# Will this change to a Trainium2 kernel pass its check?

The kernel runs 3 model parts in a row (tinystar, lstm, stablelm) on the 8 cores of one Trainium2 chip. It is written with Tile and Bass and kept as a source tree under src/, which a build step joins into one file. The check builds it, runs it in the instruction-level simulator with the race detector on, and compares the outputs with a reference. The source before the change passes.

## The change

~~~diff
--- a/src/common/exchange.py
+++ b/src/common/exchange.py
@@ -1,9 +1,9 @@
-from src.common.types import GROUP
+from concourse import mybir
+from concourse.libnrt import PhysicalAddress, logical_to_physical_core_id
+from concourse.replica_groups import get_dma_mask_from_physical
+from src.common.types import CORES, GROUP
 def gather(tc, out, mine, pattern, sizes=None, stream=None):
-    with tc.collective(replica_groups=GROUP, shared_outs=[out], sems=1, stream=stream) as cc:
-        (recv,) = cc.sems
-        inc = cc.remote_dma_broadcast_einops(out, mine, remote_sem=recv, repeat=pattern, sizes=sizes)
-        return cc.wait_inc(recv, inc, acquire=[out])
+    return gather_parts(tc, [(out, mine)], pattern, sizes, stream)[0]
 def gather_parts(tc, parts, pattern, sizes=None, stream=None):
     outs = [out for out, _ in parts]
     with tc.collective(replica_groups=GROUP, shared_outs=outs, sems=len(parts), stream=stream) as cc:
@@ -11,4 +11,24 @@
         for recv, (out, mine) in zip(cc.sems, parts):
             sent.append((recv, cc.remote_dma_broadcast_einops(out, mine, remote_sem=recv, repeat=pattern, sizes=sizes), out))
         return [cc.wait_inc(recv, inc, acquire=[out]) for recv, inc, out in sent]
+def route_to_first(arm):
+    rank = arm.logical % CORES
+    phys = logical_to_physical_core_id(arm.logical - rank, arm.node_id_4)
+    first = PhysicalAddress.from_phys(phys, arm.node_id_4)
+    return rank, first.pnc, first.rid, get_dma_mask_from_physical(arm.pa.phys, first.phys)
+def send_to_first(core, out, slot, mine, stream):
+    tc = core.tc
+    with tc.collective(replica_groups=GROUP, shared_outs=[out], sems=1, stream=stream) as cc:
+        (recv,) = cc.sems
+        total = {}
+        for arm in tc.SwitchCoreId([mybir.EngineType.Pool], n=128):
+            rank, pid, routing_id, mask = route_to_first(arm)
+            total.setdefault(arm.logical - rank, {})[rank] = bin(mask).count("1")
+            cc.remote_dma(slot(rank), mine, remote_sem=recv, pid=pid, routing_id=routing_id, dma_engine_mask=mask)
+        (arrived,) = {sum(engines.values()) for engines in total.values()}
+        for arm in tc.SwitchCoreId([mybir.EngineType.Pool], n=128):
+            if arm.logical % CORES == 0:
+                cc.wait_inc(recv, arrived, acquire=[out])
+def store_on_first(core, engine, out, source):
+    engine.dma_start(out=out, in_=source, cond=core.pid < 1)
 
--- a/src/tinystar/handover.py
+++ b/src/tinystar/handover.py
@@ -1,4 +1,4 @@
-from src.common.exchange import gather, gather_parts
+from src.common.exchange import gather_parts, send_to_first, store_on_first
 from src.common.types import BF16, P
 from src.tinystar.config import KT, TOKENS, WIDTH
 FIRST = 32
@@ -26,6 +26,7 @@
     return [out for out, _ in parts]
 def store_output(core, y0, out):
     rows = core.arena.tile("outputs", [P, 8, WIDTH], BF16, name="y0_all")
-    gather(core.tc, rows[:], y0[:], "R m d -> S m R d", stream="outputs")
-    core.nc.sync.dma_start(out=out[:, :].rearrange("(m c) d -> m (c d)", c=8), in_=rows[:].rearrange("m c d -> m (c d)"))
+    send_to_first(core, rows[:], lambda rank: rows[:, rank, :], y0[:], "outputs")
+    target = out[:, :].rearrange("(m c) d -> m (c d)", c=8)
+    store_on_first(core, core.nc.sync, target, rows[:].rearrange("m c d -> m (c d)"))
 
~~~

## Review

The change replaces the broadcast of y0 to every core by a send to the first core and a conditional store. Which lines of src/ use gather, the collective, SwitchCoreId, store_output or the stream named outputs?

~~~text
$ grep -rnE 'gather\(|gather_parts|collective\(|SwitchCoreId|store_output|"outputs"|stream=|cond=|\.pid' src
src/tinystar/handover.py:1:from src.common.exchange import gather, gather_parts
src/tinystar/handover.py:24:    marks = gather_parts(core.tc, flat, "R p f -> S p R f")
src/tinystar/handover.py:27:def store_output(core, y0, out):
src/tinystar/handover.py:28:    rows = core.arena.tile("outputs", [P, 8, WIDTH], BF16, name="y0_all")
src/tinystar/handover.py:29:    gather(core.tc, rows[:], y0[:], "R m d -> S m R d", stream="outputs")
src/tinystar/layer.py:10:    core.nc.sync.dma_start(out=raw[:], in_=rows[bass.ds(core.pid, 1), :, :].squeeze(0))
src/tinystar/project.py:27:    mark = gather(core.tc, every[:], mine[:], "R (j m) f -> S (R m) j f", sizes={"m": 16})
src/schedule.py:37:            late = lstm_weights.row_vectors(ins, core.pid) + stablelm_weights.row_vectors(ins)
src/schedule.py:49:        store_input = lambda: handover.store_output(core, y0, outs[0])
src/common/core.py:9:        self.pid = tc.nc.partition_id()
src/common/consts.py:12:            ("step", step[bass.ds(core.pid, 1), :, :].squeeze(0)),
src/common/plan.py:59:    ("outputs", 12288),
src/common/exchange.py:2:def gather(tc, out, mine, pattern, sizes=None, stream=None):
src/common/exchange.py:3:    with tc.collective(replica_groups=GROUP, shared_outs=[out], sems=1, stream=stream) as cc:
src/common/exchange.py:7:def gather_parts(tc, parts, pattern, sizes=None, stream=None):
src/common/exchange.py:9:    with tc.collective(replica_groups=GROUP, shared_outs=outs, sems=len(parts), stream=stream) as cc:
src/lstm/step.py:48:    mark = gather(core.tc, state[:], mine[:], "R p f -> S p R f", stream="state")
src/lstm/output.py:12:        core.nc.scalar.dma_start(out=raw[:], in_=part[:, :, bass.ds(core.pid % 6, 1), :].squeeze(2))
src/lstm/output.py:30:    gather(core.tc, rows[:], mine[:], "R (c j) u -> S (j c) R u", sizes={"c": 8}, stream="rows")
src/lstm/output.py:35:    rows = core.arena.tile("outputs", [SEQS, 8, n, P], BF16, name="y1_late")
src/lstm/output.py:38:    gather(core.tc, flat, mine, "R (c j) f -> S (j c) R f", sizes={"c": 8}, stream="outputs")
src/lstm/state.py:9:    mine = ins["lstm_c0"][:, :].rearrange("(j c) (b u) -> b c j u", c=8, u=P)[bass.ds(core.pid, 1)].squeeze(0)
src/loads.py:9:    w_in, w_back, lstm_o = lstm.loads(ins, core.pid)
src/stablelm/output.py:8:    core.nc.sync.dma_start(out=own[:], in_=x[:, bass.ds((core.pid % 4) * MINE, MINE)])
src/stablelm/output.py:14:    gather(core.tc, every[:].rearrange("p r i b -> p r (i b)"), flat, "R p f -> S p R f", stream="rows")
src/stablelm/output.py:21:    gather(core.tc, rows[:], mine[:], "R p f -> S p R f", stream="rows")
~~~

That result showed gather with stream outputs in handover.py line 29 and lstm/output.py line 38, both taking arena slot outputs of 12288 in plan.py line 59; store_output is called from schedule.py line 49. In what order does the schedule run the two uses?

~~~text
$ cat -n src/schedule.py | sed -n '1,75p'
1	from contextlib import ExitStack
2	from concourse import mybir
3	from src.common.core import Core
4	from src.common.stream import Stream
5	from src.common.vectors import Columns, Rows
6	from src.loads import bulk
7	from src.lstm import layer as lstm
8	from src.lstm import state as lstm_state
9	from src.lstm import weights as lstm_weights
10	from src.stablelm import layer as stablelm
11	from src.stablelm import weights as stablelm_weights
12	from src.stablelm.cache import Keys
13	from src.tinystar import handover
14	from src.tinystar import layer as tinystar
15	from src.tinystar import weights as tinystar_weights
16	BY_HAND = {mybir.EngineType.PE, mybir.EngineType.Activation, mybir.EngineType.DVE}
17	BUDGET = (4, 4, 5, 6, 6, 6, 6, 6)
18	def run(tc, ins, outs):
19	    with ExitStack() as stack:
20	        core = Core(stack, tc)
21	        stack.enter_context(tc.manual_schedule(engines=BY_HAND))
22	        x = tinystar.load_tokens(core, ins)
23	        core.stream = Stream(core, bulk(core, ins))
24	        core.stream.start("q0")
25	        core.load_consts()
26	        core.consts.load("eye")
27	        core.gains = Columns(core, "gains", tinystar_weights.gain_vectors(ins, ("g_a", "b_a")), core.nc.scalar)
28	        core.consts.cast("eye")
29	        core.gains.cast()
30	        core.rows = Rows(core, "rows", tinystar_weights.row_vectors(ins, ("b_k", "b_v", "b_q")), core.nc.scalar)
31	        core.consts.load("step", "spread", "split")
32	        loaded = []
33	        def load_rest():
34	            late = tinystar_weights.gain_vectors(ins, ("g_m", "b_m")) + tinystar_weights.hidden_bias(ins)
35	            core.gains_late = Columns(core, "gains_late", late + stablelm_weights.gain_vectors(ins), core.nc.sync)
36	            core.rows_tiny = Rows(core, "rows_tiny", tinystar_weights.row_vectors(ins, ("b_o", "b_down")), core.nc.sync)
37	            late = lstm_weights.row_vectors(ins, core.pid) + stablelm_weights.row_vectors(ins)
38	            core.rows_late = Rows(core, "rows_late", late, core.nc.sync)
39	            loaded.extend(lstm_state.load_state(core, ins))
40	        keys = Keys(core, "turn_keys")
41	        x = tinystar.run(core, x, load_rest, keys.turn_groups)
42	        y0 = handover.round_output(core, x)
43	        xt = handover.send_input(core, y0)
44	        keys.turn_groups(2)
45	        keys.role = "late"
46	        core.spare.add(keys.task())
47	        def start_stablelm(first, second):
48	            core.spare.add(stablelm.task(core, keys, ins, first, second, outs[2]))
49	        store_input = lambda: handover.store_output(core, y0, outs[0])
50	        lstm.run(core, loaded, xt, outs[1], start_stablelm, store_input, lambda t: BUDGET[t])
51	        core.spare.finish()
~~~

The first result showed lstm/output.py lines 35 and 38 using the same slot outputs and the same stream. What does that file do with the slot and what does it read afterwards?

~~~text
$ cat -n src/lstm/output.py | sed -n '1,50p'
1	from concourse import bass
2	from src.common.exchange import gather
3	from src.common.types import BF16, F32, P
4	from src.lstm.config import KT, SEQS, STEPS
5	EARLY = 2
6	def own_inputs(core, xt):
7	    mine = core.arena.tile("x_mine", [P, STEPS, SEQS], BF16, name="x_mine")
8	    at = first = 0
9	    for part in xt:
10	        n = part.shape[-1] // 12
11	        raw = core.arena.tile("x_raw", [P, 8, 12 * n], BF16, at=at, name=f"x_raw{first}")
12	        core.nc.scalar.dma_start(out=raw[:], in_=part[:, :, bass.ds(core.pid % 6, 1), :].squeeze(2))
13	        for t in range(n):
14	            out = mine[:, first + t, :].rearrange("p (c j) -> p c j", c=8)
15	            core.nc.gpsimd.tensor_copy(out, raw[:, :, 12 * t : 12 * (t + 1)])
16	        at, first = at + 192 * n, first + n
17	    return mine
18	def project_rows(core, t, x_mine, state, w_o, out):
19	    nc = core.nc
20	    bank = core.arena.bank("rows", [SEQS, P], F32, name=f"y1_{t}_bank")
21	    nc.tensor.matmul(bank[:], x_mine[:, t, :], core.consts.eye[:], start=True, stop=False)
22	    nc.tensor.matmul(bank[:], core.consts.ones[0:1, 0:SEQS], core.rows_late.at("lstm_b_o", 0, P), start=False, stop=False)
23	    for k in range(KT):
24	        nc.tensor.matmul(bank[:], state[:, k, :], w_o[:, k, :], start=False, stop=k == KT - 1)
25	    nc.vector.tensor_copy(out, bank[:])
26	def early_rows(core, t, x_mine, state, w_o, out):
27	    mine = core.arena.tile("y1_mine", [SEQS, P], BF16, at=256 * t, name=f"y1_mine{t}")
28	    project_rows(core, t, x_mine, state, w_o, mine[:])
29	    rows = core.arena.tile("y1", [SEQS, 8, P], BF16, at=2048 * t, name=f"y1_{t}")
30	    gather(core.tc, rows[:], mine[:], "R (c j) u -> S (j c) R u", sizes={"c": 8}, stream="rows")
31	    core.nc.sync.dma_start(out=out[SEQS * t : SEQS * (t + 1), :], in_=rows[:].rearrange("s r u -> s (r u)"))
32	    return rows
33	def late_rows(core, mine, out):
34	    n = STEPS - EARLY
35	    rows = core.arena.tile("outputs", [SEQS, 8, n, P], BF16, name="y1_late")
36	    flat = rows[:].rearrange("s r t u -> s r (t u)")
37	    mine = mine[:].rearrange("s t u -> s (t u)")
38	    gather(core.tc, flat, mine, "R (c j) f -> S (j c) R f", sizes={"c": 8}, stream="outputs")
39	    for t in range(n):
40	        step = out[SEQS * (EARLY + t) : SEQS * (EARLY + t + 1), :].rearrange("s (r u) -> s r u", u=P)
41	        core.nc.sync.dma_start(out=step, in_=rows[:, :, t, :])
~~~

The first result showed no SwitchCoreId in src/. Where in the tile library are the collective, the SwitchCoreId and wait_inc defined?

~~~text
$ grep -rnE 'def (collective|SwitchCoreId|switch_core_id|remote_dma|wait_inc|remote_dma_broadcast_einops|_collective\w*|\w*shared_outs\w*)\(' lib/concourse
(library or docs, not printed)
~~~

The search pointed to tile.py: wait_inc at line 727, remote_dma at 1108, collective at 2266, allocation at 2324, release at 2559 and SwitchCoreId at 2623. Which accesses wait for the arrivals of a wait_inc?

~~~text
$ cat -n lib/concourse/tile.py | sed -n '727,806p'
(library or docs, not printed)
~~~

The wait_inc text showed that arms may announce different totals, that a dependent behind the join takes the largest one while other arms are padded to it, and that later accesses by this core to the acquired buffers wait for the arrivals. It does not say what releases the source of a send without local_sem. What do Tile's remote_dma rules say of the source's release and of local_sem?

~~~text
$ cat -n lib/concourse/tile.py | sed -n '1108,1187p'
(library or docs, not printed)
~~~

The remote_dma rules showed that Tile assigns the completion semaphore which releases the source, unless local_sem names one. The hazards now open: outputs being rewritten before the store has read it, and a later collective's ready signal. The allocation at line 2324 is where the ready signal waits are likely set. What does the ready signal wait for, and which slots and stream does it use?

~~~text
$ cat -n lib/concourse/tile.py | sed -n '2346,2425p'
(library or docs, not printed)
~~~

The text at tile.py lines 2363 to 2369 asks for alternating barrier semaphores when a body does not tie every core to every other. The new body ties the cores to the first core alone, so a further hazard is a later ready signal on stream outputs counted at an earlier barrier. How are the signal and its waits built?

~~~text
$ cat -n lib/concourse/tile.py | sed -n '2425,2504p'
(library or docs, not printed)
~~~

The signal at tile.py lines 2482 to 2492 releases the shared tiles and is given the slots whose announced arrivals it waits for. The hazard of an early ready signal on stream outputs is still open. Which places in lib/concourse check that a barrier's increments cannot be confused with those of a later barrier?

~~~text
$ grep -rnE 'semaphore race|alternate_barrier|_barrier_sets|before its own|next ready signal|signal(s|led)? again|barrier.*(ambiguous|unordered|overtake)' lib/concourse
(library or docs, not printed)
~~~

The search pointed to tile.py lines 619 to 623, the class text on what ties a collective to the next one. What does the class text require of a body whose cores await nothing?

~~~text
$ cat -n lib/concourse/tile.py | sed -n '590,668p'
(library or docs, not printed)
~~~

Lines 618 to 623 of tile.py hold the next signal on the same groups, stream and alternate_barrier_sems behind the core's own receives, and the other cores receive nothing here, so the early-signal hazard stays open. The schedule passes store_input to the LSTM layer's run. At which step does it run there, and which step gathers follow it before late_rows?

~~~text
$ cat -n src/lstm/layer.py | sed -n '1,33p'
1	from src.common.types import BF16, P
2	from src.lstm.config import SEQS, STEPS
3	from src.lstm.output import EARLY, early_rows, late_rows, own_inputs, project_rows
4	from src.lstm.state import turn_state
5	from src.lstm.step import Gates, share_state
6	def run(core, loaded, xt, out, on_rows, store_input, budget):
7	    state, cell = turn_state(core, *loaded)
8	    stream = core.stream
9	    w_in, w_back, w_o = stream.get("w_in"), stream.get("w_back"), stream.get("lstm_o")
10	    x_mine = own_inputs(core, xt)
11	    late = core.arena.tile("y1_mine", [SEQS, STEPS - EARLY, P], BF16, at=512, name="y1_mine_late")
12	    gates = Gates(core, 0)
13	    gates.drive(xt, w_in)
14	    early, before = [], None
15	    for t in range(STEPS):
16	        gates.recur(state, w_back)
17	        cell, mine = gates.close(cell)
18	        before, state = state, share_state(core, t, mine)
19	        if t + 1 < STEPS:
20	            gates = Gates(core, t + 1)
21	            gates.drive(xt, w_in)
22	        if 0 < t <= EARLY:
23	            early.append(early_rows(core, t - 1, x_mine, before, w_o, out))
24	        elif t > EARLY:
25	            project_rows(core, t - 1, x_mine, before, w_o, late[:, t - 1 - EARLY, :])
26	        if t == EARLY:
27	            on_rows(*early)
28	        core.spare.fill(budget(t))
29	        if t == EARLY:
30	            store_input()
31	    project_rows(core, STEPS - 1, x_mine, state, w_o, late[:, STEPS - 1 - EARLY, :])
32	    late_rows(core, late, out)
~~~

Lines 15 to 32 of layer.py place store_input at t equal to EARLY (2), with the share_state gathers of the later steps before late_rows. The early-signal hazard stays open for late_rows. tile.py lines 2559 and 2623 were named earlier as the release and SwitchCoreId. Does the closing of the collective add any tie between cores, or refuse a wait in one arm?

~~~text
$ cat -n lib/concourse/tile.py | sed -n '2559,2638p'
(library or docs, not printed)
~~~

Lines 2567 to 2573 of tile.py refuse a body marked as one in which some cores skip the wait for its entry barrier, unless its path as a whole waits; the message speaks of a tc.Switch by partition id with the wait in some arms alone. They add no closing tie between the cores. The early signal on stream outputs stays open in its order and weighs most; the compared cores also stay open. Does the changed kernel show a semaphore race?

## Verdict

1. The change replaces the gather of y0 to every core by a send to the first core; that core alone announces arrivals, and the store has cond core.pid < 1.
2. Source y0: remote_dma lines 1119-1123 give the send a completion semaphore that releases it.
3. Slot outputs: the ready signal at tile.py 2482-2492 releases the shared tiles. By wait_inc lines 756-760 the join pads the other arms, so the store likely still waits.
4. Cores 1 to 7 no longer write outs[0]. Lines read did not show whether the check compares those copies: open, wrong values possible.
5. Heaviest: before, each core waited for all arrivals before its next signal on this stream (tile.py 618-623). Now cores 1 to 7 receive nothing, and 2567-2573 add no closing tie between the cores. late_rows (output.py 38) uses stream outputs and the same barrier semaphores. send_to_first opens without alternate_barrier_sems, which 2363-2367 ask for where the transfers leave some pair of a group's cores untied. The high-priority signal of late_rows can count at another core's earlier barrier. The share_state gathers of layer.py 15-18 may order it, but no line read proves that. It likely fires.

Forecast: semaphore race.

## The check

~~~text
tile_stack_tinystar_lstm_stablelm.py: 36 modules, 1305 lines
E   concourse.bass_interp.WorkerRaceCondition: Worker process crashed during simulation: 1 (exit code 1), 2 (exit code 1), 3 (exit code 1), 4 (exit code 1), 5 (exit code 1), 7 (exit code 1), 8 (exit code 1)
E   Worker 1 raised bass_rust.SemaphoreRace: Pool (I-2543) waits for semaphore $252 monotonic_252 >= 16, which can be met by core 1 (I-2536) (incremented it to 2), core 4 (I-2536) (incremented it to 4), core 0 (I-2536) (incremented it to 6), core 3 (I-2536) (incremented it to 8), core 7 (I-2536) (incremented it to 10), core 6 (I-2536) (incremented it to 12), core 5 (I-2536) (incremented it to 14), core 2 (I-2536) (incremented it to 16) and also by core 4 (I-2536) (incremented it to 4), core 0 (I-2536) (incremented it to 6), core 3 (I-2536) (incremented it to 8), core 7 (I-2536) (incremented it to 10), core 6 (I-2536) (incremented it to 12), core 5 (I-2536) (incremented it to 14), core 2 (I-2536) (incremented it to 16), core 5 (I-3997) (incremented it to 18): on hardware the wait may pass after either.
E   (The other workers' errors are in this exception's `raised`, and on stderr.)
1 failed
~~~

## Finding the cause

The check named monotonic_252 waited for at 16 and reachable by a second signal of core 5 (I-3997) in place of core 1's first (I-2536), so the early-signal hazard fired. The search for alternate_barrier pointed to tile.py line 1998, a message on mixed use of alternate_barrier_sems in one stream. What does that stretch allow for a named stream?

~~~text
$ cat -n lib/concourse/tile.py | sed -n '1978,2012p'
(library or docs, not printed)
~~~

The other open point is how the barrier semaphores of a stream are keyed. What gives a collective on the same groups its own barrier semaphores?

~~~text
$ cat -n lib/concourse/tile.py | sed -n '1854,1900p'
(library or docs, not printed)
~~~

The patch would touch the changed exchange.py or handover.py. Which exact lines of the changed exchange.py open the collective and carry the stream?

~~~text
$ cat -n src/common/exchange.py | sed -n '1,36p'
1	from concourse import mybir
2	from concourse.libnrt import PhysicalAddress, logical_to_physical_core_id
3	from concourse.replica_groups import get_dma_mask_from_physical
4	from src.common.types import CORES, GROUP
5	def gather(tc, out, mine, pattern, sizes=None, stream=None):
6	    return gather_parts(tc, [(out, mine)], pattern, sizes, stream)[0]
7	def gather_parts(tc, parts, pattern, sizes=None, stream=None):
8	    outs = [out for out, _ in parts]
9	    with tc.collective(replica_groups=GROUP, shared_outs=outs, sems=len(parts), stream=stream) as cc:
10	        sent = []
11	        for recv, (out, mine) in zip(cc.sems, parts):
12	            sent.append((recv, cc.remote_dma_broadcast_einops(out, mine, remote_sem=recv, repeat=pattern, sizes=sizes), out))
13	        return [cc.wait_inc(recv, inc, acquire=[out]) for recv, inc, out in sent]
14	def route_to_first(arm):
15	    rank = arm.logical % CORES
16	    phys = logical_to_physical_core_id(arm.logical - rank, arm.node_id_4)
17	    first = PhysicalAddress.from_phys(phys, arm.node_id_4)
18	    return rank, first.pnc, first.rid, get_dma_mask_from_physical(arm.pa.phys, first.phys)
19	def send_to_first(core, out, slot, mine, stream):
20	    tc = core.tc
21	    with tc.collective(replica_groups=GROUP, shared_outs=[out], sems=1, stream=stream) as cc:
22	        (recv,) = cc.sems
23	        total = {}
24	        for arm in tc.SwitchCoreId([mybir.EngineType.Pool], n=128):
25	            rank, pid, routing_id, mask = route_to_first(arm)
26	            total.setdefault(arm.logical - rank, {})[rank] = bin(mask).count("1")
27	            cc.remote_dma(slot(rank), mine, remote_sem=recv, pid=pid, routing_id=routing_id, dma_engine_mask=mask)
28	        (arrived,) = {sum(engines.values()) for engines in total.values()}
29	        for arm in tc.SwitchCoreId([mybir.EngineType.Pool], n=128):
30	            if arm.logical % CORES == 0:
31	                cc.wait_inc(recv, arrived, acquire=[out])
32	def store_on_first(core, engine, out, source):
33	    engine.dma_start(out=out, in_=source, cond=core.pid < 1)
~~~

Which stream names does the changed src/ use?

~~~text
$ grep -rnE 'stream="|"outputs"|send_to_first|store_on_first' src
src/tinystar/handover.py:1:from src.common.exchange import gather_parts, send_to_first, store_on_first
src/tinystar/handover.py:28:    rows = core.arena.tile("outputs", [P, 8, WIDTH], BF16, name="y0_all")
src/tinystar/handover.py:29:    send_to_first(core, rows[:], lambda rank: rows[:, rank, :], y0[:], "outputs")
src/tinystar/handover.py:31:    store_on_first(core, core.nc.sync, target, rows[:].rearrange("m c d -> m (c d)"))
src/common/plan.py:59:    ("outputs", 12288),
src/common/exchange.py:19:def send_to_first(core, out, slot, mine, stream):
src/common/exchange.py:32:def store_on_first(core, engine, out, source):
src/lstm/step.py:48:    mark = gather(core.tc, state[:], mine[:], "R p f -> S p R f", stream="state")
src/lstm/output.py:30:    gather(core.tc, rows[:], mine[:], "R (c j) u -> S (j c) R u", sizes={"c": 8}, stream="rows")
src/lstm/output.py:35:    rows = core.arena.tile("outputs", [SEQS, 8, n, P], BF16, name="y1_late")
src/lstm/output.py:38:    gather(core.tc, flat, mine, "R (c j) f -> S (j c) R f", sizes={"c": 8}, stream="outputs")
src/stablelm/output.py:14:    gather(core.tc, every[:].rearrange("p r i b -> p r (i b)"), flat, "R p f -> S p R f", stream="rows")
src/stablelm/output.py:21:    gather(core.tc, rows[:], mine[:], "R p f -> S p R f", stream="rows")
~~~

Line 1861 of tile.py gives alternating collectives a key of their own, and line 1892 two sets; lines 1996 to 2001 concern an entry, which exchange.py line 21 does not pass. The grep showed late_rows at output.py line 38 on the same stream. What does line 1917 do for a named stream?

~~~text
$ cat -n lib/concourse/tile.py | sed -n '1904,1976p'
(library or docs, not printed)
~~~

Line 1917 of tile.py lets alternation into the key of signal order for the unnamed stream alone, and does not bar a named stream from alternating; line 1861 gives that kind a key apart from late_rows. Exhausted ids remain a possible obstacle, as no line read shows how many are left. Does the change pass with alternate_barrier_sems set in send_to_first?

The message names monotonic_252, awaited by Pool at 16: eight signals of 2 each (I-2536). It can also be met without core 1's I-2536, with core 5's later I-3997 in its place. The new send_to_first (exchange.py lines 21 to 31) opens a collective on stream outputs in which data flow to the first core alone, so cores 1 to 7 receive nothing there and no arrivals of this collective hold back their next signal. That signal, likely I-3997, is the entry of late_rows (output.py line 38) on the same stream, groups and barrier semaphore. Before, the gather gave each core arrivals from all cores ahead of that signal. Line 21 of the changed exchange.py set it off: it opens an untied body without alternate_barrier_sems.

~~~diff
--- a/src/common/exchange.py
+++ b/src/common/exchange.py
@@ -18,7 +18,7 @@
     return rank, first.pnc, first.rid, get_dma_mask_from_physical(arm.pa.phys, first.phys)
 def send_to_first(core, out, slot, mine, stream):
     tc = core.tc
-    with tc.collective(replica_groups=GROUP, shared_outs=[out], sems=1, stream=stream) as cc:
+    with tc.collective(replica_groups=GROUP, shared_outs=[out], sems=1, stream=stream, alternate_barrier_sems=True) as cc:
         (recv,) = cc.sems
         total = {}
         for arm in tc.SwitchCoreId([mybir.EngineType.Pool], n=128):
~~~

The send to the first core takes barrier semaphores of its own, apart from those of late_rows, so a signal of late_rows cannot count at its barrier. The semaphore race should vanish and the check likely passes; the open risks are a shortage of semaphore ids and a comparison of the unwritten copies on cores 1 to 7.

~~~text
tile_stack_tinystar_lstm_stablelm.py: 36 modules, 1305 lines
Relative error of output 0 in the simulator: 4.516e-03
Relative error of output 1 in the simulator: 4.788e-03
Relative error of output 2 in the simulator: 5.883e-03
1 passed
~~~

## Why

In the changed src/common/exchange.py, send_to_first sends y0 into tile y0_all of the first core alone, on stream outputs, whose next collective is that of late_rows in src/lstm/output.py. Cores 1 to 7 receive nothing in send_to_first, so none of its arrivals holds back their next ready signal. The SemaphoreRace fits this: Pool waits for monotonic_252 >= 16, which eight I-2536 signals can meet, or seven of them without core 1's plus core 5's I-3997. No printed line names the source of I-3997; late_rows is likely. With alternate_barrier_sems=True added in send_to_first alone, the check passed, which bears this out.

In these runs, the one-way send failed without alternate_barrier_sems on the groups and stream of late_rows and held with it, while the gather of y0 from every core to every core held without it.

Read before the verdict: src/schedule.py:1-75, src/lstm/output.py:1-50, lib/concourse/tile.py:727-806, lib/concourse/tile.py:1108-1187, lib/concourse/tile.py:2346-2425, lib/concourse/tile.py:2425-2504, lib/concourse/tile.py:590-668, src/lstm/layer.py:1-33, lib/concourse/tile.py:2559-2638.
